# Will this change to a Trainium2 kernel pass its check?

The kernel runs 3 model parts in a row (beit, dsv2, gptneo) on the 8 cores of one Trainium2 chip. It is written with Tile and Bass and kept as a source tree under src/, which a build step joins into one file. The check builds it, runs it in the instruction-level simulator with the race detector on, and compares the outputs with a reference. The source before the change passes.

## The change

~~~diff
--- a/src/beit/attention.py
+++ b/src/beit/attention.py
@@ -1,32 +1,34 @@
 from concourse import mybir
+from src.beit.qkv import values
 from src.common.consts import first_column
 from src.common.order import NUMBER
 from src.common.sems import RING
 from src.common.softmax import attend
 ACT = mybir.ActivationFunctionType
-def run(nc, arena, c, t, s, at, values):
+SCORES = (0, 1, 2, 6)
+def run(nc, arena, c, t, s, at):
     bv = first_column("beit_b_v")
+    own = (slice(0, 64), slice(64, 128))
     for n in (NUMBER["beit.hank0"], NUMBER["beit.hank1"]):
         nc.tensor.wait_ge(s.ring[n % RING], 16 * (n // RING + 1))
-    def scores(n):
-        h, i = n // 4, n % 4
-        own, q = slice(h * 64, h * 64 + 64), slice(i * 128, (i + 1) * 128)
-        lo = 384 - 128 * i
-        nc.tensor.matmul(arena.bank(n % 3), c.flip[:], t.hank[:, h, lo:lo + 512], start=True, stop=False)
-        nc.tensor.matmul(arena.bank(n % 3), t.qT[own, q], t.kT[own, :], start=False, stop=True).then_inc(s.pe, 1)
-    def mix(h):
-        own = slice(h * 64, h * 64 + 64)
+    def scores(tiles):
+        for n in tiles:
+            lo = 384 - 128 * (n // 2)
+            nc.tensor.matmul(arena.bank(SCORES[n % 4]), c.flip[:], t.hank[:, n % 2, lo:lo + 512], start=True, stop=False)
+        for n in tiles:
+            q = slice(n // 2 * 128, n // 2 * 128 + 128)
+            nc.tensor.matmul(arena.bank(SCORES[n % 4]), t.qT[own[n % 2], q], t.kT[own[n % 2], :], start=False, stop=True).then_inc(s.pe, 1)
+    def mix(_):
         for r in range(4):
-            mm = nc.tensor.matmul(arena.banks[4 + h][own, :], t.v[:, r, own], t.pt[:, h, r, :], start=r == 0, stop=r == 3)
+            for h in range(2):
+                mm = nc.tensor.matmul(arena.banks[4][own[h], :], t.v[:, r, own[h]], t.pt[:, h, r, :], start=r == 0, stop=r == 3)
         mm.then_inc(s.pe, 1)
-    def leave(h):
-        own = slice(h * 64, h * 64 + 64)
-        nc.scalar.activation(t.mixT[own, :], arena.banks[4 + h][own, :], ACT.Identity,
-                             bias=c.cols_a[own, bv:bv + 1], scale=1.0).then_inc(s.act, 1)
-    nc.tensor.wait_ge(s.dve, at[2])
+    def leave(_):
+        nc.scalar.activation(t.mixT[:], arena.bank(4), ACT.Identity, bias=c.cols_a[:, bv:bv + 1], scale=1.0).then_inc(s.act, 1)
+    nc.tensor.wait_ge(s.dve, at[2] - 1)
     nc.tensor.wait_ge(s.act, at[1])
-    at, left = attend(nc, arena, c, s, at, [512] * 8, scores, t.p, t.small[:, 8:40], (3, 7),
-                      lambda n: t.pt[:, n // 4, :, n % 4 * 128:n % 4 * 128 + 128], (0, 1, 2, 4, 5, 6), {0: (5, (2, 3)), 1: (8, (6, 7))}, mix, leave, 6,
-                      lambda at: values(nc, arena, t, s, at))
+    at, left = attend(nc, arena, c, s, at, [512] * 8, SCORES, 2, scores, t.p, t.small[:, 8:40], (3, 7),
+                      lambda n: t.pt[:, n % 2, :, n // 2 * 128:n // 2 * 128 + 128], (0, 1, 2, 4, 5, 6), {0: (8, (6, 7))}, mix, leave,
+                      None, lambda n, pe, act: values(nc, arena, t, s, n, pe, act))
     return at
 
--- a/src/beit/qkv.py
+++ b/src/beit/qkv.py
@@ -21,23 +21,28 @@
                 mm.then_inc(s.pe, 1)
     for n, group in enumerate("ab"):
         turn_columns(nc, arena, c, s, group, 7 - n)
-        nc.vector.wait_ge(s.pe, pe + 3 + n)
-        keep_columns(nc, arena, c, s, group, 7 - n)
+    nc.vector.wait_ge(s.pe, pe + 3)
+    keep_columns(nc, arena, c, s, "a", 7)
     nc.vector.wait_ge(s.dve, dve + 1)
     nc.vector.tensor_scalar(t.qT[:], arena.bank(4), c.cols_a[:, bq:bq + 1], config.SCALE, ALU.add, ALU.mult).then_inc(s.dve, 1)
+    nc.vector.wait_ge(s.pe, pe + 4)
+    keep_columns(nc, arena, c, s, "b", 6)
     nc.scalar.wait_ge(s.dve, dve + 1)
     nc.scalar.activation(t.kT[:], arena.bank(5), ACT.Identity, bias=c.cols_a[:, bk:bk + 1], scale=1.0).then_inc(s.act, 1)
     return pe + 4, act + 1, dve + 3, pool
-def values(nc, arena, t, s, at):
-    pe, act, dve, pool = at
-    load = NUMBER["beit.wv"]
-    nc.tensor.wait_ge(s.ring[load % RING], 16 * (load // RING + 1))
-    for r in range(4):
-        for k in range(8):
-            mm = nc.tensor.matmul(arena.bank(7)[:, r * 128:(r + 1) * 128], t.hT[:, k, r * 128:(r + 1) * 128], t.wv[:, k, :],
-                                  start=k == 0, stop=k == 7)
+def values(nc, arena, t, s, r, pe, act):
+    if r == 0:
+        load = NUMBER["beit.wv"]
+        nc.tensor.wait_ge(s.ring[load % RING], 16 * (load // RING + 1))
+    if r > 3:
+        return pe, act
+    for k in range(8):
+        mm = nc.tensor.matmul(arena.bank(5)[:, r * 128:(r + 1) * 128], t.hT[:, k, r * 128:(r + 1) * 128], t.wv[:, k, :],
+                              start=k == 0, stop=k == 7)
+    if r < 3:
+        return pe, act
     mm.then_inc(s.pe, 1)
     nc.scalar.wait_ge(s.pe, pe + 1)
-    nc.scalar.copy(t.v[:, :, :], arena.bank(7).rearrange("p (r e) -> p r e", r=4)).then_inc(s.act, 1)
-    return pe + 1, act + 1, dve, pool
+    nc.scalar.copy(t.v[:, :, :], arena.bank(5).rearrange("p (r e) -> p r e", r=4)).then_inc(s.act, 1)
+    return pe + 1, act + 1
 
--- a/src/beit/stages.py
+++ b/src/beit/stages.py
@@ -36,9 +36,9 @@
         consts.load_first(nc, c, s, k.ins)
         consts.load_columns(nc, c, s, k.ins)
         at = norm_in.run(nc, arena, c, t, s)
-        done.update({(s.dve, at[2] + 1): [c.cols_a[:]], (s.dve, at[2] + 2): [c.cols_b[:]]})
+        done.update({(s.dve, at[2] + 1): [c.cols_a[:]], (s.dve, at[2] + 3): [c.cols_b[:]]})
         at = qkv.run(nc, arena, c, t, s, at)
-        at = mix.run(nc, arena, c, t, s, at, qkv.values)
+        at = mix.run(nc, arena, c, t, s, at)
         settle(done, s, at, [t.x, t.h, t.hT, t.stats, t.aggr, t.small, t.wq, t.wk, t.wv, t.qT, t.kT, t.v, t.p, t.pt, t.mixT, t.hank,
                              t.gb, c.eye, c.flip, c.ones, c.first, c.rows_a, c.rows_b, c.eps6, *arena.banks])
 def gains(k):
--- a/src/common/order.py
+++ b/src/common/order.py
@@ -4,9 +4,9 @@
     "dsv2.wkvr2", "dsv2.wkvr3", "dsv2.lift",
     "dsv2.wo",
     "dsv2.wg0",
-    "dsv2.wu0",
+    "dsv2.wu0", "dsv2.wg1",
     "gptneo.k0", "gptneo.k1",
-    "dsv2.wg1", "dsv2.wu1", "dsv2.sg1", "dsv2.su1", "dsv2.wd0", "dsv2.wd1", "dsv2.wd2", "dsv2.wd3",
+    "dsv2.wu1", "dsv2.sg1", "dsv2.su1", "dsv2.wd0", "dsv2.wd1", "dsv2.wd2", "dsv2.wd3",
     "gptneo.wq", "gptneo.wk", "gptneo.wv", "gptneo.v0", "gptneo.v1", "gptneo.bo", "gptneo.wo",
 )
 NUMBER = {name: n for n, name in enumerate(ORDER)}
--- a/src/common/softmax.py
+++ b/src/common/softmax.py
@@ -3,17 +3,21 @@
 ALU = mybir.AluOpType
 ACT = mybir.ActivationFunctionType
 AX = mybir.AxisListType
-def attend(nc, arena, c, s, at, widths, scores, p, m, turned, dst, on_act, after, mix, leave, idle=None, between=None):
+def attend(nc, arena, c, s, at, widths, ring, group, scores, p, m, turned, dst, on_act, after, mix, leave, idle=None, fill=None):
     pe, act, dve, pool = at
-    count = len(widths)
+    count, ahead = len(widths), len(ring) // group
     of_scores, of_exp, evac, left, due = {}, {}, {}, {}, []
-    for n in range(3):
-        scores(n)
-        pe += 1
-        of_scores[n] = pe
+    def form(g):
+        tiles = range(g * group, min((g + 1) * group, count))
+        scores(tiles)
+        for i, n in enumerate(tiles):
+            of_scores[n] = pe + i + 1
+        return len(tiles)
+    for g in range(ahead):
+        pe += form(g)
     for n in range(-1, count + 1):
         if n + 1 < count:
-            sb, pn, k = arena.bank((n + 1) % 3, widths[n + 1]), p[:, (n + 1) % 3, 0:widths[n + 1]], 4 * n + 4
+            sb, pn, k = arena.bank(ring[(n + 1) % len(ring)], widths[n + 1]), p[:, (n + 1) % 3, 0:widths[n + 1]], 4 * n + 4
             nc.vector.wait_ge(s.pe, of_scores[n + 1])
             nc.vector.tensor_reduce(m[:, k:k + 1], sb, AX.X, ALU.max, negate=True).then_inc(s.dve, 1)
             dve += 1
@@ -21,9 +25,6 @@
             nc.scalar.activation(pn, sb, ACT.Exp, bias=m[:, k:k + 1], scale=1.0, accum_out=m[:, k + 1:k + 2]).then_inc(s.act, 1)
             act += 1
             of_exp[n + 1] = act
-        if n == -1 and between:
-            pe, act, dve, pool = between((pe, act, dve, pool))
-            of_values = act
         if 0 <= n < count:
             pn, k, w = p[:, n % 3, 0:widths[n]], 4 * n, widths[n]
             nc.vector.wait_ge(s.act, of_exp[n])
@@ -34,18 +35,16 @@
             nc.tensor.wait_ge(s.dve, dve)
             if n >= 2:
                 nc.tensor.wait_ge(*evac[n - 2])
-            elif between:
-                nc.tensor.wait_ge(s.act, of_values)
             tp = arena.bank16(turned[n % 2])
             for r in range(w // 128):
                 turn = nc.tensor.transpose(tp[:, r * 128:(r + 1) * 128], pn[:, r * 128:(r + 1) * 128], c.eye[:])
             turn.then_inc(s.pe, 1)
             pe += 1
             of_turn = pe
-            if n + 3 < count:
-                scores(n + 3)
-                pe += 1
-                of_scores[n + 3] = pe
+            if (n + 1) % group == 0 and n + 1 + (ahead - 1) * group < count:
+                pe += form((n + 1) // group + ahead - 1)
+            if fill is not None:
+                pe, act = fill(n, pe, act)
             if idle is not None:
                 warm(nc, arena, c, idle, 1)
         for h, ready in due:
--- a/src/dsv2/attention.py
+++ b/src/dsv2/attention.py
@@ -8,7 +8,8 @@
         nc.vector.tensor_scalar(t.residg[:, m, :].rearrange("p (r c) -> p r c", r=6), t.resid[:, 2:8, m, :],
                                 c.cols_b[:, g + m:g + m + 1], None, ALU.mult)
 def run(nc, arena, c, t, s, at):
-    def scores(n):
+    def scores(tiles):
+        n = tiles[0]
         h, i = n // 3, n % 3
         q, out = slice(i * 128, (i + 1) * 128), arena.bank(n % 3, 128 * (i + 1))
         nc.tensor.matmul(out, t.qn[:, h, q], t.kn[:, h, 0:128 * (i + 1)], start=True, stop=False)
@@ -25,7 +26,7 @@
     nc.tensor.wait_ge(s.act, at[1])
     nc.tensor.wait_ge(s.dve, at[2])
     (pe, act, dve, pool), left = attend(
-        nc, arena, c, s, at, [128, 256, 384] * 2, scores, t.p, t.small[:, 4:28], (4, 7),
+        nc, arena, c, s, at, [128, 256, 384] * 2, (0, 1, 2), 1, scores, t.p, t.small[:, 4:28], (4, 7),
         lambda n: t.pt[:, n // 3, 0:n % 3 + 1, n % 3 * 128:n % 3 * 128 + 128], (1, 4), {0: (3, (1, 2)), 1: (6, (4, 5))}, mix, leave)
     return (pe, act, dve, pool), left[0]
 
--- a/src/dsv2/stages.py
+++ b/src/dsv2/stages.py
@@ -15,6 +15,8 @@
         scatter(cc, 2, beit.flat(t.resid), b.y0T[:].rearrange("p d (s k) c -> p (d s) (k c)", k=2))
         done = {}
         with tc.tile_critical(name="dsv2_entry", done=done):
+            nc.sync.wait_ge(s.pe, 2)
+            k.load(done, "dsv2.wu0", "dsv2.wg1")
             warm(nc, arena, c, 6, 4)
             at = latents.norm(nc, arena, c, t, s)
             at = latents.turn(nc, arena, c, t, s, at)
@@ -24,11 +26,8 @@
             settle(done, s, at, [t.wqc, t.latn, t.ktmp, t.krot, t.kcs, t.small, t.hT0, t.hT1, t.qn, t.qr, t.qtab,
                                  c.eye, c.ones, c.cols_b, c.eps6, *arena.banks])
         gather(cc, 3, beit.flat(t.lat), t.lsrc[:].rearrange("p k c -> p (k c)"))
-        beit.rows(k)
         done = {}
         with tc.tile_critical(name="dsv2_mix", done=done):
-            nc.sync.wait_ge(s.pe, 1)
-            k.load(done, "dsv2.wu0", "dsv2.wu0")
             warm(nc, arena, c, 0, 10)
             at = lift.run(nc, arena, c, t, s)
             at, first = mix.run(nc, arena, c, t, s, at)
@@ -37,6 +36,7 @@
                                  c.eye, c.ones, c.mask, c.cols_b, *arena.banks])
         for h, (dst, src) in enumerate(((t.mix0, t.mixs0), (t.mix1, t.mixs1))):
             gather(cc, 4 + h, dst[:], src[:])
+        beit.rows(k)
 def experts(k):
     nc, tc, arena, c, s, t = k.nc, k.tc, k.arena, k.c, k.s, k.d
     with tc.collective(replica_groups=EVERY, shared_outs=[x[:] for x in (t.xg0, t.xg1, t.ssall, t.x2all)], sems=4) as cc:
@@ -58,7 +58,7 @@
     done = {}
     with tc.tile_critical(name="dsv2_up", done=done):
         nc.sync.wait_ge(s.pe, 1)
-        k.load(done, "dsv2.wg1", "gptneo.wo")
+        k.load(done, "dsv2.wu1", "gptneo.wo")
         warm(nc, arena, c, 7, 3)
         at = hidden.up(nc, arena, c, t, s)
         settle(done, s, at, [t.xg0, t.xg1, t.wg, t.wu, t.ssall, t.rst, t.rstg, t.gates, t.t1, t.t2, t.sil, t.hid, c.ones, c.eye, c.ones32,
~~~

## Review

The diff regroups BEiT scores, moves values to bank 5, moves the load of dsv2.wg1 into dsv2_entry and moves beit.rows after the gathers. This read of src/common/softmax.py asks in what order the attend routine issues its waits, increments, transposes and evacuations.

~~~text
$ cat -n src/common/softmax.py | sed -n '1,80p'
1	from concourse import mybir
2	from src.common.warm import warm
3	ALU = mybir.AluOpType
4	ACT = mybir.ActivationFunctionType
5	AX = mybir.AxisListType
6	def attend(nc, arena, c, s, at, widths, scores, p, m, turned, dst, on_act, after, mix, leave, idle=None, between=None):
7	    pe, act, dve, pool = at
8	    count = len(widths)
9	    of_scores, of_exp, evac, left, due = {}, {}, {}, {}, []
10	    for n in range(3):
11	        scores(n)
12	        pe += 1
13	        of_scores[n] = pe
14	    for n in range(-1, count + 1):
15	        if n + 1 < count:
16	            sb, pn, k = arena.bank((n + 1) % 3, widths[n + 1]), p[:, (n + 1) % 3, 0:widths[n + 1]], 4 * n + 4
17	            nc.vector.wait_ge(s.pe, of_scores[n + 1])
18	            nc.vector.tensor_reduce(m[:, k:k + 1], sb, AX.X, ALU.max, negate=True).then_inc(s.dve, 1)
19	            dve += 1
20	            nc.scalar.wait_ge(s.dve, dve)
21	            nc.scalar.activation(pn, sb, ACT.Exp, bias=m[:, k:k + 1], scale=1.0, accum_out=m[:, k + 1:k + 2]).then_inc(s.act, 1)
22	            act += 1
23	            of_exp[n + 1] = act
24	        if n == -1 and between:
25	            pe, act, dve, pool = between((pe, act, dve, pool))
26	            of_values = act
27	        if 0 <= n < count:
28	            pn, k, w = p[:, n % 3, 0:widths[n]], 4 * n, widths[n]
29	            nc.vector.wait_ge(s.act, of_exp[n])
30	            nc.vector.reciprocal(m[:, k + 2:k + 3], m[:, k + 1:k + 2]).then_inc(s.dve, 1)
31	            nc.vector.wait_ge(s.dve, dve + 1)
32	            nc.vector.tensor_scalar(pn, pn, m[:, k + 2:k + 3], None, ALU.mult).then_inc(s.dve, 1)
33	            dve += 2
34	            nc.tensor.wait_ge(s.dve, dve)
35	            if n >= 2:
36	                nc.tensor.wait_ge(*evac[n - 2])
37	            elif between:
38	                nc.tensor.wait_ge(s.act, of_values)
39	            tp = arena.bank16(turned[n % 2])
40	            for r in range(w // 128):
41	                turn = nc.tensor.transpose(tp[:, r * 128:(r + 1) * 128], pn[:, r * 128:(r + 1) * 128], c.eye[:])
42	            turn.then_inc(s.pe, 1)
43	            pe += 1
44	            of_turn = pe
45	            if n + 3 < count:
46	                scores(n + 3)
47	                pe += 1
48	                of_scores[n + 3] = pe
49	            if idle is not None:
50	                warm(nc, arena, c, idle, 1)
51	        for h, ready in due:
52	            nc.scalar.wait_ge(s.pe, ready)
53	            leave(h)
54	            act += 1
55	            left[h] = act
56	        due = []
57	        if n >= 1:
58	            w = widths[n - 1]
59	            src = arena.bank16(turned[(n - 1) % 2])[:, 0:w].rearrange("p (r t) -> p r t", t=128)
60	            if n - 1 in on_act:
61	                nc.scalar.wait_ge(s.pe, before_turn)
62	                nc.scalar.copy(dst(n - 1), src).then_inc(s.act, 1)
63	                act += 1
64	                evac[n - 1] = (s.act, act)
65	            else:
66	                nc.vector.wait_ge(s.pe, before_turn)
67	                nc.vector.tensor_copy(dst(n - 1), src).then_inc(s.dve, 1)
68	                dve += 1
69	                evac[n - 1] = (s.dve, dve)
70	        if n >= 0:
71	            before_turn = of_turn
72	        for h, (last, tiles) in after.items():
73	            if n == last:
74	                for i in tiles:
75	                    nc.tensor.wait_ge(*evac[i])
76	                mix(h)
77	                pe += 1
78	                due.append((h, pe))
79	    for h, ready in due:
80	        nc.scalar.wait_ge(s.pe, ready)
~~~

The load of dsv2.wg1 moves in src/dsv2/stages.py. This read asks which criticals and collectives stand around the moved load and around beit.rows.

~~~text
$ cat -n src/dsv2/stages.py | sed -n '1,80p'
1	from contextlib import contextmanager
2	from src.beit import stages as beit
3	from src.common.exchange import EVERY, gather, scatter
4	from src.common.sems import settle
5	from src.common.warm import warm
6	from src.dsv2 import attention as mix
7	from src.dsv2 import config, down as out_sums, experts as hidden, finish as total, latents, lift, out_proj, query, weights
8	from src.gptneo import stages as gptneo
9	def attention(k):
10	    nc, tc, arena, c, s, t, b = k.nc, k.tc, k.arena, k.c, k.s, k.d, k.b
11	    land = [t.hT0, t.hT1, t.resid, t.lat, t.mix0, t.mix1]
12	    with tc.collective(replica_groups=EVERY, shared_outs=[x[:] for x in land], sems=6) as cc:
13	        for n, (dst, src) in enumerate(((t.hT0, b.h00), (t.hT1, b.h01))):
14	            gather(cc, n, beit.flat(dst), src[:].rearrange("p k c -> p (k c)"))
15	        scatter(cc, 2, beit.flat(t.resid), b.y0T[:].rearrange("p d (s k) c -> p (d s) (k c)", k=2))
16	        done = {}
17	        with tc.tile_critical(name="dsv2_entry", done=done):
18	            warm(nc, arena, c, 6, 4)
19	            at = latents.norm(nc, arena, c, t, s)
20	            at = latents.turn(nc, arena, c, t, s, at)
21	            done[(s.dve, at[2])] = [t.lsrc[:]]
22	            query.first_half(nc, arena, t)
23	            at = query.second_half(nc, arena, t, s, at)
24	            settle(done, s, at, [t.wqc, t.latn, t.ktmp, t.krot, t.kcs, t.small, t.hT0, t.hT1, t.qn, t.qr, t.qtab,
25	                                 c.eye, c.ones, c.cols_b, c.eps6, *arena.banks])
26	        gather(cc, 3, beit.flat(t.lat), t.lsrc[:].rearrange("p k c -> p (k c)"))
27	        beit.rows(k)
28	        done = {}
29	        with tc.tile_critical(name="dsv2_mix", done=done):
30	            nc.sync.wait_ge(s.pe, 1)
31	            k.load(done, "dsv2.wu0", "dsv2.wu0")
32	            warm(nc, arena, c, 0, 10)
33	            at = lift.run(nc, arena, c, t, s)
34	            at, first = mix.run(nc, arena, c, t, s, at)
35	            done[(s.act, first)] = [t.mixs0[:]]
36	            settle(done, s, at, [t.lat, t.latv, t.lift, t.kn, t.v, t.qn, t.qr, t.p, t.pt, t.small, t.mixs1, t.resid, t.residg,
37	                                 c.eye, c.ones, c.mask, c.cols_b, *arena.banks])
38	        for h, (dst, src) in enumerate(((t.mix0, t.mixs0), (t.mix1, t.mixs1))):
39	            gather(cc, 4 + h, dst[:], src[:])
40	def experts(k):
41	    nc, tc, arena, c, s, t = k.nc, k.tc, k.arena, k.c, k.s, k.d
42	    with tc.collective(replica_groups=EVERY, shared_outs=[x[:] for x in (t.xg0, t.xg1, t.ssall, t.x2all)], sems=4) as cc:
43	        done = {}
44	        with tc.tile_critical(name="dsv2_out", done=done):
45	            nc.sync.wait_ge(s.pe, 1)
46	            k.load(done, "gptneo.k0", "gptneo.k1")
47	            warm(nc, arena, c, 3, 16)
48	            at = out_proj.run(nc, arena, c, t, s)
49	            done.update({(s.dve, 1): [t.xgs0[:]], (s.dve, 4): [t.xgs1[:]], (s.dve, 5): [t.x2T[:]]})
50	            settle(done, s, at, [t.wo, t.mix0, t.mix1, t.resid, t.residg, t.x2T, t.sq, t.ssrow, c.ones, c.eye, c.cols_b,
51	                                 *[arena.banks[i] for i in (0, 1, 2, 3)]])
52	        gather(cc, 0, t.xg0[:], t.xgs0[:])
53	        gather(cc, 1, t.xg1[:], t.xgs1[:])
54	        gather(cc, 2, t.ssall[:], t.ssrow[:], "R p c -> S (R p) c")
55	        gather(cc, 3, t.x2all[:], t.x2T[:, :, 368:384], "R p m c -> S p R m c")
56	    gptneo.keys(k, 0)
57	    gptneo.keys(k, 1)
58	    done = {}
59	    with tc.tile_critical(name="dsv2_up", done=done):
60	        nc.sync.wait_ge(s.pe, 1)
61	        k.load(done, "dsv2.wg1", "gptneo.wo")
62	        warm(nc, arena, c, 7, 3)
63	        at = hidden.up(nc, arena, c, t, s)
64	        settle(done, s, at, [t.xg0, t.xg1, t.wg, t.wu, t.ssall, t.rst, t.rstg, t.gates, t.t1, t.t2, t.sil, t.hid, c.ones, c.eye, c.ones32,
65	                             c.eps6, *[arena.banks[i] for i in (0, 1, 2, 3, 4, 7)]])
66	@contextmanager
67	def sums(k):
68	    t, g = k.d, k.g
69	    land = [t.yall0, t.yall1, t.y16all, t.y1all0, t.y1all1, g.mixall, g.oall]
70	    with k.tc.collective(replica_groups=EVERY, shared_outs=[x[:] for x in land] + [k.rows0[:, :]], sems=8) as cc:
71	        yield cc
72	def last_tokens(k, cc):
73	    nc, arena, s, t = k.nc, k.arena, k.s, k.d
74	    done = {}
75	    with k.tc.tile_critical(name="dsv2_last", done=done):
76	        out_sums.last_tokens(nc, arena, t, s)
77	        warm(nc, arena, k.c, 6, 2)
78	        at = out_sums.turn_last(nc, arena, k.c, t, s)
79	        settle(done, s, at, [t.hid, t.wd, t.y16r, t.y16s, k.c.eye, k.c.ones, *[arena.banks[i] for i in (4, 5, 6)]])
80	    gather(cc, 0, t.y16all[:], t.y16s[:].rearrange("p k t -> p (k t)"))
~~~

The reads showed attend's order and the old places of the loads: dsv2.wu0 in dsv2_mix, dsv2.wg1 in dsv2_up. By the diff, dsv2_entry now loads both. The new load waits until s.pe reaches 2 in dsv2_entry. This read asks which PE instructions of latents give the first two increments and what waits stand ahead of them.

~~~text
$ cat -n src/dsv2/latents.py | sed -n '1,53p'
1	from concourse import mybir
2	from src.common.consts import first_column
3	from src.common.order import NUMBER
4	from src.common.sems import RING
5	ALU = mybir.AluOpType
6	ACT = mybir.ActivationFunctionType
7	def project(nc, arena, b, t, s, p):
8	    for part in (p // 2 * 2, p // 2 * 2 + 1) if p % 2 == 0 else ():
9	        load = NUMBER[f"dsv2.wkvr{part}"]
10	        nc.tensor.wait_ge(s.ring[load % RING], 16 * (load // RING + 1))
11	    nc.tensor.wait_ge(s.dve, 3 * p + 3)
12	    last = []
13	    for out, cols in ((arena.bank(0, rows=64), slice(0, 512)), (arena.bank(3, 64, rows=64), slice(512, 576))):
14	        for k in (2 * p, 2 * p + 1):
15	            for half in range(2):
16	                mm = nc.tensor.matmul(out, b.y0g[:, half, k, :], t.wkvr[:, 8 * half + k, cols],
17	                                      start=k == 0 and half == 0, stop=k == 7 and half == 1)
18	        last.append(mm)
19	    return last
20	def norm(nc, arena, c, t, s):
21	    lat, rot = arena.bank(0, rows=64), arena.bank(3, 64, rows=64)
22	    root, total, k512, scale = (t.small[0:64, i:i + 1] for i in range(4))
23	    nc.scalar.activation(k512, root, ACT.Square, scale=512.0 ** -0.5).then_inc(s.act, 1)
24	    nc.scalar.activation(t.latn[:], lat, ACT.Square, accum_out=total).then_inc(s.act, 1)
25	    nc.scalar.wait_ge(s.act, 2)
26	    nc.scalar.activation(total, total, ACT.Ln, bias=c.eps6[0:64, :], scale=k512).then_inc(s.act, 1)
27	    nc.scalar.wait_ge(s.act, 3)
28	    nc.scalar.activation(total, total, ACT.Exp, scale=-0.5).then_inc(s.act, 1)
29	    nc.vector.scalar_tensor_tensor(t.ktmp[:, 0, :], rot, root, t.kcs[:, 0:64], ALU.mult, ALU.mult)
30	    nc.vector.scalar_tensor_tensor(t.ktmp[:, 1, 0:32], rot[:, 32:64], root, t.kcs[:, 64:96], ALU.mult, ALU.mult)
31	    nc.vector.scalar_tensor_tensor(t.ktmp[:, 1, 32:64], rot[:, 0:32], root, t.kcs[:, 96:128], ALU.mult, ALU.mult).then_inc(s.dve, 1)
32	    nc.vector.wait_ge(s.dve, 1)
33	    for d in range(2):
34	        add = nc.vector.tensor_tensor(t.krot[:, d, :], t.ktmp[:, 0, :], t.ktmp[:, 1, :], ALU.add)
35	    add.then_inc(s.dve, 1)
36	    nc.vector.wait_ge(s.act, 4)
37	    nc.vector.tensor_tensor(scale, root, total, ALU.mult).then_inc(s.dve, 1)
38	    nc.vector.wait_ge(s.dve, 3)
39	    nc.vector.tensor_scalar(t.latn[:], lat, scale, None, ALU.mult).then_inc(s.dve, 1)
40	    return 0, 4, 4, 0
41	def turn(nc, arena, c, t, s, at):
42	    pe, act, dve, pool = at
43	    g = first_column("dsv2_g_c")
44	    tp = arena.bank16(5)
45	    nc.tensor.wait_ge(s.dve, dve)
46	    for k in range(4):
47	        nc.tensor.transpose(tp[:, k * 64:(k + 1) * 64], t.latn[:, k * 128:(k + 1) * 128], c.eye[0:64, 0:64])
48	    nc.tensor.transpose(tp[:, 256:320], t.krot[:, :, :].rearrange("p d c -> p (d c)"), c.eye[0:64, 0:64]).then_inc(s.pe, 1)
49	    nc.vector.wait_ge(s.pe, pe + 1)
50	    nc.vector.tensor_tensor(t.lsrc[:, 0:4, :], tp[:, 0:256].rearrange("p (k t) -> p k t", k=4),
51	                            c.cols_b[:, g:g + 4].unsqueeze(2).broadcast_to([128, 4, 64]), ALU.mult)
52	    nc.vector.tensor_copy(t.lsrc[:, 4, :], tp[:, 256:320]).then_inc(s.dve, 1)
53	    return pe + 1, act, dve + 1, pool
~~~

Latents.turn returns one PE increment, so the second one must come from the query. This asks whether query.second_half increments s.pe once more in dsv2_entry, and after which waits.

~~~text
$ cat -n src/dsv2/query.py | sed -n '1,22p'
1	from concourse import mybir
2	from src.dsv2 import config
3	ALU = mybir.AluOpType
4	BANKS = (4, 1, 2, 7)
5	def first_half(nc, arena, t):
6	    for k in range(4):
7	        for n, bank in enumerate(BANKS):
8	            nc.tensor.matmul(arena.bank(bank, 384), t.wqc[:, k, n * 128:(n + 1) * 128], t.hT0[:, 2:8, k, :], start=k == 0, stop=False)
9	def second_half(nc, arena, t, s, at):
10	    pe, act, dve, pool = at
11	    for n, bank in enumerate(BANKS):
12	        out = arena.bank(bank, 384)
13	        for k in range(4):
14	            mm = nc.tensor.matmul(out, t.wqc[:, 4 + k, n * 128:(n + 1) * 128], t.hT1[:, 2:8, k, :], start=False, stop=k == 3)
15	        mm.then_inc(s.pe, 1)
16	        if n % 2:
17	            nc.vector.wait_ge(s.pe, pe + n + 1)
18	            nc.vector.tensor_tensor(t.qr[:, n // 2, :], out, t.qtab[:], ALU.mult).then_inc(s.dve, 1)
19	        else:
20	            nc.scalar.wait_ge(s.pe, pe + n + 1)
21	            nc.scalar.mul(t.qn[:, n // 2, :], out, config.SCALE).then_inc(s.act, 1)
22	    return pe + 4, act + 2, dve + 2, pool
~~~

Query.second_half gives four PE increments, so s.pe reaches 5 in dsv2_entry, past the wait of 2. The hazards now are bank 6, from scores against keep_columns, and the load order. This asks how keep_columns reads its bank.

~~~text
$ cat -n src/common/consts.py | sed -n '1,65p'
1	from concourse import mybir
2	from src.common.arena import BF16, F32, P
3	ALU = mybir.AluOpType
4	MASKED = -(2.0 ** 100)
5	TABLE = {
6	    "const.eye": ("const", 0, [P, P], BF16),
7	    "const.flip": ("const", 256, [P, P], BF16),
8	    "const.ones": ("const", 512, [P, P], BF16),
9	    "const.mask": ("const", 768, [P, P], BF16),
10	    "const.eye32": ("const", 1024, [P, P], F32),
11	    "const.ones32": ("const", 1536, [P, P], F32),
12	    "const.halves": ("const", 10240, [P, P], F32),
13	    "const.rows_a": ("const", 2048, [P, P], BF16),
14	    "const.rows_b": ("const", 2304, [P, P], BF16),
15	    "const.cols_a": ("const", 2560, [P, 64], F32),
16	    "const.cols_b": ("const", 2816, [P, 64], F32),
17	    "const.first": ("const", 3136, [P, 2, 8], BF16),
18	    "const.eps6": ("const", 3072, [P, 1], F32),
19	    "const.eps5": ("const", 3104, [P, 1], F32),
20	}
21	COLUMNS = {
22	    "a": [("beit_b_q", 1), ("beit_b_k", 1), ("beit_b_v", 1), ("beit_g_m", 8),
23	          ("beit_b_m", 8), ("beit_b_up", 4), ("beit_b_down", 8), ("beit_ls_m", 8)],
24	    "b": [("dsv2_g_a", 16), ("dsv2_g_c", 4), ("dsv2_g_m", 2), ("gptneo_g_a", 16), ("gptneo_b_a", 16)],
25	}
26	def first_column(name):
27	    for group in COLUMNS.values():
28	        at = 0
29	        for key, n in group:
30	            if key == name:
31	                return at
32	            at += n
33	    raise KeyError(name)
34	def build(nc, c):
35	    g = nc.gpsimd
36	    g.memset(c.ones[:], 1.0)
37	    g.memset(c.ones32[:], 1.0)
38	    g.affine_select(c.eye[:], c.ones[:], [[-1, P]], ALU.is_equal, 0.0, base=0, channel_multiplier=1)
39	    g.affine_select(c.flip[:], c.ones[:], [[1, P]], ALU.is_equal, 0.0, base=1 - P, channel_multiplier=1)
40	    g.affine_select(c.eye32[:], c.ones32[:], [[-1, P]], ALU.is_equal, 0.0, base=0, channel_multiplier=1)
41	    g.memset(c.halves[:], 0.0)
42	    for at in (-64, 0, 64):
43	        g.affine_select(c.halves[:], c.halves[:], [[-1, P]], ALU.not_equal, 0.5, base=at, channel_multiplier=1)
44	    g.memset(c.eps6[:], 1e-6)
45	    g.memset(c.eps5[:], 1e-5)
46	    g.memset(c.mask[:], 0.0)
47	    g.affine_select(c.mask[:], c.mask[:], [[-1, P]], ALU.is_ge, MASKED, base=0, channel_multiplier=1)
48	def load_columns(nc, c, s, ins):
49	    for group, rows, sem in (("a", c.rows_a, s.cols_a), ("b", c.rows_b, s.cols_b)):
50	        at = 0
51	        for key, n in COLUMNS[group]:
52	            nc.scalar.dma_start(rows[at:at + n, :], ins[key][:].rearrange("(k p) -> k p", p=P)).then_inc(sem, 16)
53	            at += n
54	def load_first(nc, c, s, ins):
55	    for n, key in enumerate(("beit_g_a", "beit_b_a")):
56	        nc.scalar.dma_start(c.first[:, n, :], ins[key][:].rearrange("(p k) -> p k", k=8)).then_inc(s.first, 16)
57	def turn_columns(nc, arena, c, s, group, bank):
58	    n = sum(n for _, n in COLUMNS[group])
59	    rows, sem = (c.rows_a, s.cols_a) if group == "a" else (c.rows_b, s.cols_b)
60	    nc.tensor.wait_ge(sem, 16 * len(COLUMNS[group]))
61	    nc.tensor.transpose(arena.bank16(bank)[:, 0:n], rows[0:n, :], c.eye[0:n, 0:n]).then_inc(s.pe, 1)
62	def keep_columns(nc, arena, c, s, group, bank):
63	    n = sum(n for _, n in COLUMNS[group])
64	    cols = c.cols_a if group == "a" else c.cols_b
65	    nc.vector.tensor_copy(cols[:, 0:n], arena.bank16(bank)[:, 0:n]).then_inc(s.dve, 1)
~~~

The bank of keep_columns group b is 6 by the diff, and tile 3 of the opening groups now uses bank 6. This asks which increments of s.dve and s.pe precede the attention entry in qkv.

~~~text
$ cat -n src/beit/qkv.py | sed -n '1,42p'
1	from concourse import mybir
2	from src.beit import config
3	from src.beit.norm_in import ON_ACT
4	from src.common.consts import first_column, keep_columns, turn_columns
5	from src.common.order import NUMBER
6	from src.common.sems import RING
7	ALU = mybir.AluOpType
8	ACT = mybir.ActivationFunctionType
9	def run(nc, arena, c, t, s, at):
10	    pe, act, dve, pool = at
11	    bq, bk = first_column("beit_b_q"), first_column("beit_b_k")
12	    for n in (NUMBER["beit.wq"], NUMBER["beit.wk"]):
13	        nc.tensor.wait_ge(s.ring[n % RING], 16 * (n // RING + 1))
14	    for k in range(8):
15	        on_act = sum(j in ON_ACT for j in range(k + 1))
16	        nc.tensor.wait_ge(s.act, act - 4 + on_act)
17	        nc.tensor.wait_ge(s.dve, dve - 4 + k + 1 - on_act)
18	        for bank, w in ((4, t.wq), (5, t.wk)):
19	            mm = nc.tensor.matmul(arena.bank(bank), w[:, k, :], t.hT[:, k, :], start=k == 0, stop=k == 7)
20	            if k == 7:
21	                mm.then_inc(s.pe, 1)
22	    for n, group in enumerate("ab"):
23	        turn_columns(nc, arena, c, s, group, 7 - n)
24	        nc.vector.wait_ge(s.pe, pe + 3 + n)
25	        keep_columns(nc, arena, c, s, group, 7 - n)
26	    nc.vector.wait_ge(s.dve, dve + 1)
27	    nc.vector.tensor_scalar(t.qT[:], arena.bank(4), c.cols_a[:, bq:bq + 1], config.SCALE, ALU.add, ALU.mult).then_inc(s.dve, 1)
28	    nc.scalar.wait_ge(s.dve, dve + 1)
29	    nc.scalar.activation(t.kT[:], arena.bank(5), ACT.Identity, bias=c.cols_a[:, bk:bk + 1], scale=1.0).then_inc(s.act, 1)
30	    return pe + 4, act + 1, dve + 3, pool
31	def values(nc, arena, t, s, at):
32	    pe, act, dve, pool = at
33	    load = NUMBER["beit.wv"]
34	    nc.tensor.wait_ge(s.ring[load % RING], 16 * (load // RING + 1))
35	    for r in range(4):
36	        for k in range(8):
37	            mm = nc.tensor.matmul(arena.bank(7)[:, r * 128:(r + 1) * 128], t.hT[:, k, r * 128:(r + 1) * 128], t.wv[:, k, :],
38	                                  start=k == 0, stop=k == 7)
39	    mm.then_inc(s.pe, 1)
40	    nc.scalar.wait_ge(s.pe, pe + 1)
41	    nc.scalar.copy(t.v[:, :, :], arena.bank(7).rearrange("p (r e) -> p r e", r=4)).then_inc(s.act, 1)
42	    return pe + 1, act + 1, dve, pool
~~~

Consts lines 62 to 65 and qkv show group b read from bank 6. The points on bank 6 may depend on what the simulator orders between DVE and PE. This asks where the documents describe the race detector and its idea of ordering.

~~~text
$ grep -rnE 'race detector|race_detect|detect_race|happens.before|vector clock' docs
(library or docs, not printed)
~~~

The docs search pointed to the PSUM page at lines 189 to 206 for the conflict rule. This read asks whether two engines on one bank need a semaphore order or merely separate times.

~~~text
$ cat -n docs/trainium-docs/memories/02-psum.md | sed -n '180,222p'
(library or docs, not printed)
~~~

The docs at line 206 say unordered accesses of two engines to one bank and quadrant raise PsumBankConflict. The arrangement of waits at the attention entry was seen in the diff alone. This read asks which waits stand before the first scores in the unchanged source, including the wait on s.dve.

~~~text
$ cat -n src/beit/attention.py | sed -n '1,31p'
1	from concourse import mybir
2	from src.common.consts import first_column
3	from src.common.order import NUMBER
4	from src.common.sems import RING
5	from src.common.softmax import attend
6	ACT = mybir.ActivationFunctionType
7	def run(nc, arena, c, t, s, at, values):
8	    bv = first_column("beit_b_v")
9	    for n in (NUMBER["beit.hank0"], NUMBER["beit.hank1"]):
10	        nc.tensor.wait_ge(s.ring[n % RING], 16 * (n // RING + 1))
11	    def scores(n):
12	        h, i = n // 4, n % 4
13	        own, q = slice(h * 64, h * 64 + 64), slice(i * 128, (i + 1) * 128)
14	        lo = 384 - 128 * i
15	        nc.tensor.matmul(arena.bank(n % 3), c.flip[:], t.hank[:, h, lo:lo + 512], start=True, stop=False)
16	        nc.tensor.matmul(arena.bank(n % 3), t.qT[own, q], t.kT[own, :], start=False, stop=True).then_inc(s.pe, 1)
17	    def mix(h):
18	        own = slice(h * 64, h * 64 + 64)
19	        for r in range(4):
20	            mm = nc.tensor.matmul(arena.banks[4 + h][own, :], t.v[:, r, own], t.pt[:, h, r, :], start=r == 0, stop=r == 3)
21	        mm.then_inc(s.pe, 1)
22	    def leave(h):
23	        own = slice(h * 64, h * 64 + 64)
24	        nc.scalar.activation(t.mixT[own, :], arena.banks[4 + h][own, :], ACT.Identity,
25	                             bias=c.cols_a[own, bv:bv + 1], scale=1.0).then_inc(s.act, 1)
26	    nc.tensor.wait_ge(s.dve, at[2])
27	    nc.tensor.wait_ge(s.act, at[1])
28	    at, left = attend(nc, arena, c, s, at, [512] * 8, scores, t.p, t.small[:, 8:40], (3, 7),
29	                      lambda n: t.pt[:, n // 4, :, n % 4 * 128:n % 4 * 128 + 128], (0, 1, 2, 4, 5, 6), {0: (5, (2, 3)), 1: (8, (6, 7))}, mix, leave, 6,
30	                      lambda at: values(nc, arena, t, s, at))
31	    return at
~~~

Attention lines 26 to 27 wait for s.dve and s.act, after the ring waits of line 10. The norm_in file gives the counts that qkv receives, on which the wait at[2] - 1 rests. This asks whether norm_in reports the s.dve total that its vector increments reach, and what it puts in banks.

~~~text
$ cat -n src/beit/norm_in.py | sed -n '1,48p'
1	from concourse import mybir
2	from src.common.order import NUMBER
3	from src.common.sems import RING
4	from src.common.warm import warm
5	ALU = mybir.AluOpType
6	ACT = mybir.ActivationFunctionType
7	ON_ACT = (2, 3, 6, 7)
8	OF_STATS, OF_MEAN, OF_H = (1, 3, 6, 9), (2, 4, 7, 10), (5, 8, 11, 13)
9	def statistics(nc, c, t, s, i):
10	    load, var, rstd = NUMBER[f"beit.x{i}"], t.aggr[:, i, 1:2], t.small[:, i:i + 1]
11	    nc.vector.wait_ge(s.ring[load % RING], 16 * (load // RING + 1))
12	    nc.vector.bn_stats(t.stats[:, i, 0, :], t.x[:, i, 0:512])
13	    nc.vector.bn_stats(t.stats[:, i, 1, :], t.x[:, i, 512:1024]).then_inc(s.dve, 1)
14	    nc.vector.wait_ge(s.dve, OF_STATS[i])
15	    nc.vector.bn_aggr(t.aggr[:, i, :], t.stats[:, i, :, :]).then_inc(s.dve, 1)
16	    nc.scalar.wait_ge(s.dve, OF_MEAN[i])
17	    nc.scalar.activation(rstd, var, ACT.Ln, bias=c.eps6[:]).then_inc(s.act, 1)
18	    nc.scalar.wait_ge(s.act, 2 * i + 1)
19	    nc.scalar.activation(rstd, rstd, ACT.Exp, scale=-0.5).then_inc(s.act, 1)
20	def centre(nc, arena, c, t, s, i):
21	    nc.vector.wait_ge(s.act, 2 * i + 2)
22	    nc.vector.tensor_scalar(t.h[:, i, :], t.x[:, i, :], t.aggr[:, i, 0:1], t.small[:, i:i + 1],
23	                            ALU.subtract, ALU.mult).then_inc(s.dve, 1)
24	    nc.tensor.wait_ge(s.dve, OF_H[i])
25	    for k in range(8):
26	        out = arena.bank16(k // 2)[:, (k % 2) * 512 + i * 128:(k % 2) * 512 + (i + 1) * 128]
27	        turn = nc.tensor.transpose(out, t.h[:, i, k:1024:8], c.eye[:])
28	        if i == 3 and k % 2:
29	            turn.then_inc(s.pe, 1)
30	def run(nc, arena, c, t, s):
31	    statistics(nc, c, t, s, 0)
32	    for i in range(3):
33	        statistics(nc, c, t, s, i + 1)
34	        centre(nc, arena, c, t, s, i)
35	        warm(nc, arena, c, 5, 4)
36	    nc.vector.wait_ge(s.first, 32)
37	    nc.vector.tensor_copy(t.gb[:], c.first[:]).then_inc(s.dve, 1)
38	    centre(nc, arena, c, t, s, 3)
39	    for k in range(8):
40	        src = arena.bank16(k // 2)[:, (k % 2) * 512:(k % 2 + 1) * 512]
41	        gain, bias = t.gb[:, 0, k:k + 1], t.gb[:, 1, k:k + 1]
42	        if k in ON_ACT:
43	            nc.scalar.wait_ge(s.pe, 1 + k // 2)
44	            nc.scalar.activation(t.hT[:, k, :], src, ACT.Identity, bias=bias, scale=gain).then_inc(s.act, 1)
45	        else:
46	            nc.vector.wait_ge(s.pe, 1 + k // 2)
47	            nc.vector.tensor_scalar(t.hT[:, k, :], src, gain, bias, ALU.mult, ALU.add).then_inc(s.dve, 1)
48	    return 4, 12, 17, 0
~~~

Norm_in returns 4, 12, 17, 0 and shows s.dve reaching 17, so qkv's vector steps stand at 18, 19 and 20. Still open is wg1's reader; this asks which ring waits hidden.up makes before it reads dsv2.wg.

~~~text
$ cat -n src/dsv2/experts.py | sed -n '1,51p'
1	from concourse import mybir
2	from src.common.order import NUMBER
3	from src.common.sems import RING
4	from src.dsv2.config import HID_TILES
5	ALU = mybir.AluOpType
6	ACT = mybir.ActivationFunctionType
7	def one(nc, arena, t, s, w, name, bank, j, n):
8	    out = arena.bank(bank, 384, rows=n)
9	    for part in {0: (f"w{name}0",), 3: (f"w{name}1",), 5: (f"s{name}1",)}.get(j, ()):
10	        load = NUMBER["dsv2." + part]
11	        nc.tensor.wait_ge(s.ring[load % RING], 16 * (load // RING + 1))
12	    for m, xg in enumerate((t.xg0, t.xg1)):
13	        for r in range(8):
14	            mm = nc.tensor.matmul(out, w[:, 2 * r + m, j * 128:j * 128 + n], xg[:, r, :], start=m == 0 and r == 0, stop=m == 1 and r == 7)
15	    return mm
16	def inverse_root(nc, arena, c, t, s):
17	    ss = arena.bank(4, 384)
18	    nc.tensor.matmul(ss, c.ones32[0:8, :], t.ssall[:], start=True, stop=True).then_inc(s.pe, 1)
19	    nc.scalar.wait_ge(s.pe, 3)
20	    nc.scalar.activation(t.rst[:], ss, ACT.Ln, bias=c.eps6[:], scale=1.0 / 2048).then_inc(s.act, 1)
21	    nc.scalar.wait_ge(s.act, 1)
22	    nc.scalar.activation(t.rst[:], t.rst[:], ACT.Exp, scale=-0.5).then_inc(s.act, 1)
23	    nc.vector.wait_ge(s.act, 2)
24	    for i in range(2):
25	        nc.vector.tensor_tensor(t.rstg[:, i, :], t.rst[:], t.gates[:, i, :], ALU.mult).then_inc(s.dve, 1)
26	def up(nc, arena, c, t, s):
27	    for j, n in enumerate(HID_TILES):
28	        b = j % 2
29	        if j >= 2:
30	            nc.tensor.wait_ge(s.dve, 3 * (j - 2) + 3)
31	        one(nc, arena, t, s, t.wg, "g", b, j, n).then_inc(s.pe, 1)
32	        if j >= 2:
33	            nc.tensor.wait_ge(s.dve, 3 * (j - 2) + 4)
34	        one(nc, arena, t, s, t.wu, "u", 2 + b, j, n).then_inc(s.pe, 1)
35	        if j == 0:
36	            inverse_root(nc, arena, c, t, s)
37	        of_gate, of_up = (1, 2) if j == 0 else (2 * j + 2, 2 * j + 3)
38	        t1, t2, sil = t.t1[0:n, b, :], t.t2[0:n, b, :], t.sil[0:n, b, :]
39	        scale = t.rst[0:n, :] if j == 6 else t.rstg[0:n, 1 if j == 5 else 0, :]
40	        nc.vector.wait_ge(s.pe, of_gate)
41	        if j == 0:
42	            nc.vector.wait_ge(s.dve, 2)
43	        nc.vector.tensor_tensor(t1, arena.bank(b, 384, rows=n), t.rst[0:n, :], ALU.mult).then_inc(s.dve, 1)
44	        nc.scalar.wait_ge(s.dve, 3 * j + 3)
45	        nc.scalar.activation(sil, t1, ACT.Silu).then_inc(s.act, 1)
46	        nc.vector.wait_ge(s.pe, of_up)
47	        nc.vector.tensor_tensor(t2, arena.bank(2 + b, 384, rows=n), scale, ALU.mult).then_inc(s.dve, 1)
48	        nc.vector.wait_ge(s.act, j + 3)
49	        nc.vector.wait_ge(s.dve, 3 * j + 4)
50	        nc.vector.tensor_tensor(t.hid[0:n, j, :], t2, sil, ALU.mult).then_inc(s.dve, 1)
51	    return 15, 9, 23, 0
~~~

Experts lines 9 to 11 wait on the wg1 ring. Does the check report unordered accesses of bank 6?

## Verdict

1. The change makes the BEiT score banks (0, 1, 2, 6), so tile 3 of the opening groups is written to bank 6. It also moves keep_columns "b" behind the qT step and weakens the tensor wait to at[2] - 1.
2. Before: norm_in line 48 returns 17 for s.dve. Columns a and b made 18 and 19, qT made 20, and attention line 26 waited for 20.
3. Now: columns a make 18, qT 19, columns b 20. The tensor engine waits for 19. keep_columns b is a vector read of bank 6 (consts line 65), still unproven when the hank matmul of tile 3 writes bank 6. The s.act wait covers kT, which waits for 18. The opening groups have no other wait between them.
4. This weighs most: the PSUM page, line 206, makes unordered accesses of one bank and quadrant by two engines a conflict in the simulator's race detector. It should fire.
5. The p slots hold: tile 5 reuses the slot of tile 2, whose evacuation on scalar waits for turn 2 before exp 5. The values in bank 5 follow kT through s.act.
6. The wait for s.pe 2 in dsv2_entry is met: turn gives 1 and second_half gives 4. Rings follow NUMBER at experts lines 9 to 11.

Forecast: data race.

## The check

~~~text
tile_stack_beit_dsv2_gptneo.py: 44 modules, 1669 lines
E   concourse.bass_interp.WorkerRaceCondition: Worker process crashed during simulation: 1 (exit code 1), 2 (exit code 1), 3 (exit code 1), 4 (exit code 1), 5 (exit code 1), 6 (exit code 1), 7 (exit code 1), 8 (exit code 1)
E   Worker 1 raised bass_rust.PsumBankConflict: PSUM bank conflict (core 0): PE WRITE(bank6) and the earlier DVE READ(bank6) both use PSUM bank 6, partitions 0-31, and nothing orders them: the earlier instruction is DVE instruction #24 and engine PE is only synchronized with DVE instructions through #23. Two engines may not access one 2048-byte PSUM bank within the same 32-partition quadrant at the same time, reads included and whether or not their bytes overlap (here partitions 0-127 on DVE and 0-127 on PE): the bank is one single-ported RAM per partition and the hardware does not arbitrate. On trn2 the NEFF runs to completion and NRT reports TRAINIUM_NC_ERROR_TYPE_PSUM_COLLISION (NRT_EXEC_COMPLETED_WITH_ERR, code 1004), a colliding read can return corrupted data and a colliding Activation or DVE write is mostly dropped; measured for every pairing of a PE write, an Activation read or write and a DVE read or write in one block, clean across quadrants and across banks. Order the two with a semaphore wait, or put them on different banks. (neuron-cc's scheduler fences such pairs, in a p
E   Prior Instruction I-527 : DVE TensorCopy wait:S[pe]>=8 out=[dt.float32@timed_kernel/const.cols_b_104_set:[[64, 128], [1, 54]]] in=[dt.bfloat16@bank6_set:[[1024, 128], [1, 54]]]  update:S[dve]++1 layer=timed_kernel
E   Current Instruction I-539 :  PE Matmult out=[dt.float32@bank6_set:[[512, 128], [1, 512]]] in=[dt.bfloat16@timed_kernel/beit.hank_114_set+1152:[[1792, 128], [1, 512]], dt.bfloat16@timed_kernel/const.flip_95_set:[[128, 128], [1, 128]]] start_tensor_calc=True stop_tensor_calc=False tile_size=(128, 128) tile_position=(0, 0)  layer=timed_kernel
E   Prior READ AP: PhysicalAccessPattern(ap=[[1024, 128], [1, 54]], offset=0, dtype=dt.bfloat16, dynamic_ap_info=None, memref='bank6', memsetref='bank6_set', shape_register=None, bass_ap=None)
E   Current WRITE AP: PhysicalAccessPattern(ap=[[512, 128], [1, 512]], offset=0, dtype=dt.float32, dynamic_ap_info=None, memref='bank6', memsetref='bank6_set', shape_register=None, bass_ap=None)
E   Prior Instruction Traceback:
E     File "test_sim_stack_beit_dsv2_gptneo.py", line 1161, in test_tile_stack_beit_dsv2_gptneo
E       _rtest()
E     File "test_sim_stack_beit_dsv2_gptneo.py", line 867, in test_tile_stack_beit_dsv2_gptneo
E       _ret = tile_stack_beit_dsv2_gptneo_kernel(tc, ins, outs)
E     File "src/main.py:6, in tile_stack_beit_dsv2_gptneo_kernel
E       schedule__run(tc, ins, outs)
E     File "src/schedule.py:29, in schedule__run
E       beit_stages__attention(k)
E     File "src/beit/stages.py:40, in beit_stages__attention
E       at = beit_qkv__run(nc, arena, c, t, s, at)
E     File "src/beit/qkv.py:29, in beit_qkv__run
E       common_consts__keep_columns(nc, arena, c, s, "b", 6)
E     File "src/common/consts.py:65, in common_consts__keep_columns
E       nc.vector.tensor_copy(cols[:, 0:n], arena.bank16(bank)[:, 0:n]).then_inc(s.dve, 1)
E   Current Instruction Traceback:
E     File "test_sim_stack_beit_dsv2_gptneo.py", line 1161, in test_tile_stack_beit_dsv2_gptneo
E       _rtest()
E     File "test_sim_stack_beit_dsv2_gptneo.py", line 867, in test_tile_stack_beit_dsv2_gptneo
E       _ret = tile_stack_beit_dsv2_gptneo_kernel(tc, ins, outs)
E     File "src/main.py:6, in tile_stack_beit_dsv2_gptneo_kernel
E       schedule__run(tc, ins, outs)
E     File "src/schedule.py:29, in schedule__run
E       beit_stages__attention(k)
E     File "src/beit/stages.py:41, in beit_stages__attention
E       at = beit_attention__run(nc, arena, c, t, s, at)
E     File "src/beit/attention.py:30, in beit_attention__run
E       at, left = common_softmax__attend(nc, arena, c, s, at, [512] * 8, beit_attention__SCORES, 2, scores, t.p, t.small[:, 8:40], (3, 7),
E     File "src/common/softmax.py:17, in common_softmax__attend
E       pe += form(g)
E     File "src/common/softmax.py:12, in form
E       scores(tiles)
E     File "src/beit/attention.py:17, in scores
E       nc.tensor.matmul(arena.bank(beit_attention__SCORES[n % 4]), c.flip[:], t.hank[:, n % 2, lo:lo + 512], start=True, stop=False)
E   (The other workers' errors are in this exception's `raised`, and on stderr.)
1 failed
~~~

## Finding the cause

The check did report bank 6: the PE write at src/beit/attention.py line 17 is ordered with DVE instructions through #23 alone, and the cols_b copy is #24. Does a wait for that copy, placed before tile 3 alone, let the check go through?

PsumBankConflict names the DVE copy of keep_columns "b" (src/beit/qkv.py line 29, src/common/consts.py line 65), which reads bank 6, and the hank matmul at src/beit/attention.py line 17, which writes bank 6. norm_in hands over s.dve at 17; columns a make 18, qT 19, columns b 20. The change moved columns b after qT and let the tensor engine wait for at[2] - 1 = 19. SCORES then gives tile 3 bank 6, and attend forms two groups of two tiles before its loop, with no further wait. DVE instruction #24 thus stays unordered with the PE write. Tiles 0 to 2 use banks 0, 1 and 2, so tile 3 alone needs s.dve at 20.

~~~diff
--- a/src/beit/attention.py
+++ b/src/beit/attention.py
@@ -14,6 +14,8 @@
     def scores(tiles):
         for n in tiles:
             lo = 384 - 128 * (n // 2)
+            if n == 3:
+                nc.tensor.wait_ge(s.dve, at[2])
             nc.tensor.matmul(arena.bank(SCORES[n % 4]), c.flip[:], t.hank[:, n % 2, lo:lo + 512], start=True, stop=False)
         for n in tiles:
             q = slice(n // 2 * 128, n // 2 * 128 + 128)
~~~

The conflict on bank 6 should be gone, since PE then waits for s.dve 20 before the first score write there, while the first group still starts at 19. The kernel likely passes; the later loads and rows remain unproven by a run.

~~~text
tile_stack_beit_dsv2_gptneo.py: 44 modules, 1671 lines
Relative error of output 0 in the simulator: 3.509e-03
Relative error of output 1 in the simulator: 5.953e-03
Relative error of output 2 in the simulator: 6.323e-03
1 passed
~~~

## Why

In src/beit/qkv.py the change moves keep_columns "b", a DVE copy out of bank 6, behind the qT step. norm_in returns 17 for s.dve, so columns a make 18, qT 19 and columns b 20. In src/beit/attention.py PE then waits for at[2] - 1, which is 19, while SCORES sends tile 3 to bank 6. The check raised PsumBankConflict between that copy and the hank matmul: PE was synchronized with DVE instructions through #23, and the copy is #24. With a wait for at[2] added before tile 3 and everything else in the change kept, the kernel passed. In the source before the change and in the version that passed, no BEiT score matmul wrote bank 6 before PE had waited for s.dve 20; in the version that failed, one did.

Read before the verdict: src/common/softmax.py:1-80, src/dsv2/stages.py:1-80, src/dsv2/latents.py:1-53, src/dsv2/query.py:1-22, src/common/consts.py:1-65, src/beit/qkv.py:1-42, docs/trainium-docs/memories/02-psum.md:180-222, src/beit/attention.py:1-31, src/beit/norm_in.py:1-48, src/dsv2/experts.py:1-51.
